# Will this change to a Trainium2 kernel pass its check?

The kernel runs 4 model parts in a row (lintf, samvit, mingru, tinystar) on the 8 cores of one Trainium2 chip. It is written with Tile and Bass and kept as a source tree under src/, which a build step joins into one file. The check builds it, runs it in the instruction-level simulator with the race detector on, and compares the outputs with a reference. The source before the change passes.

## The change

~~~diff
--- a/src/common/consts.py
+++ b/src/common/consts.py
@@ -9,6 +9,7 @@
     ("const", "flag_state", [P, 1], F32),
     ("const", "flag_k", [P, 1], F32),
     ("const", "flag_sums", [P, 1], F32),
+    ("const", "flag_normed", [P, 1], F32),
     ("const", "flag_z", [P, 1], F32),
 ]
 def make(k, s):
--- a/src/common/norm.py
+++ b/src/common/norm.py
@@ -13,11 +13,9 @@
     if who == "act":
         return s.act.activation(out, in_, ACT.Identity, bias=b, scale=g, after=after)
     return s.dve.tensor_scalar(out, in_, g, b, OP.mult, OP.add, after=after)
-def feature_norm(k, s, tag, x, xb, h, kts, width, eps, gain, shift, banks, after, idle=(0, 0, 0)):
+def squares(k, s, tag, x, xb, kts, width, shift, banks, after, idle=(0, 0, 0)):
     _, nd, n = x.shape
-    nk = len(kts)
-    sq, t, rstd = k.t[f"{tag}_sq"], k.t[f"{tag}_t"], k.t[f"{tag}_rstd"]
-    src, m = x, after[0]
+    sq, src, m = k.t[f"{tag}_sq"], x, after[0]
     if shift is not None:
         tot = bank(k, banks[0], [P, n])
         m = mm.chain(s.pe, ((tot, k.t["ones"][:], xb[:, kt, :]) for kt in kts), after=[after[1]])
@@ -29,13 +27,21 @@
     var = bank(k, banks[1], [P, n])
     m = mm.chain(s.pe, ((var, k.t["ones"][:], sq[:, kt, :]) for kt in kts), after=[m], last=[sq])
     mm.idle(k, s, idle[1], idle[2])
+    return centred, m
+def normalize(k, s, tag, x, h, kts, width, eps, gain, shift, banks, after=(None, None)):
+    _, nd, n = x.shape
+    nk = len(kts)
+    t, rstd, src = k.t[f"{tag}_t"], k.t[f"{tag}_rstd"], x if shift is None else k.t[f"{tag}_c"][:]
     for lo, hi in ((0, nd), (nd, nk)):
         if hi > lo:
-            g = s.dve.tensor_tensor(t[:, lo:hi, :], src[:, kts[lo] : kts[lo] + hi - lo, :], vectors.spread(k, gain, lo, hi, n), OP.mult, after=[centred])
-    m = inverse_root(k, s, rstd[:], var, 1.0 / width, eps, [m], last=[k.banks[banks[1]]])
+            g = s.dve.tensor_tensor(t[:, lo:hi, :], src[:, kts[lo] : kts[lo] + hi - lo, :], vectors.spread(k, gain, lo, hi, n), OP.mult, after=[after[0]])
+    m = inverse_root(k, s, rstd[:], bank(k, banks[1], [P, n]), 1.0 / width, eps, [after[1]], last=[k.banks[banks[1]]])
     out = h if shift is None else t
-    m = s.dve.tensor_tensor(out[:, 0:nk, :], t[:, 0:nk, :], spread(rstd[:], nk, n), OP.mult, after=[m, g])
+    m = s.dve.tensor_tensor(out[:, 0:nk, :], t[:, 0:nk, :], spread(rstd[:], nk, n), OP.mult, after=[g, m])
     if shift is not None:
         m = s.dve.tensor_tensor(h[:, 0:nk, :], t[:, 0:nk, :], vectors.spread(k, shift, 0, nk, n), OP.add, after=[m])
     return [m] * nk
+def feature_norm(k, s, tag, x, xb, h, kts, width, eps, gain, shift, banks, after, idle=(0, 0, 0)):
+    marks = squares(k, s, tag, x, xb, kts, width, shift, banks, after, idle)
+    return normalize(k, s, tag, x, h, kts, width, eps, gain, shift, banks, marks)
 
--- a/src/lintf/second.py
+++ b/src/lintf/second.py
@@ -18,6 +18,14 @@
     ready = norm.feature_norm(k, s, "lin", x2[:], x2b[:], k.t["lin_hn"], range(KT), WIDTH, EPS, "lintf_g_m", "lintf_b_m", b["norm"], (xf, xb), idle)
     s.holds(x2, x2b, *(k.t["lin_" + n] for n in ("sq", "c", "t", "rstd", "hn")), k.t["ones"], k.t[EPS], k.t["cols_lintf"])
     return ready
+def norm_piece(k, s, half, first):
+    b, x2, n = plan.REST[half], k.t["lin_x2"], "lin"
+    if first:
+        norm.squares(k, s, n, x2[:], k.t["lin_x2b"][:], range(KT), WIDTH, "lintf_b_m", b["norm"], (None, None))
+        s.holds(x2, k.t["lin_x2b"], k.t["lin_sq"], k.t["lin_c"], k.t["ones"], k.banks[b["norm"][1]])
+    else:
+        norm.normalize(k, s, n, x2[:], k.t["lin_hn"], range(KT), WIDTH, EPS, "lintf_g_m", "lintf_b_m", b["norm"])
+        s.holds(*(k.t["lin_" + n] for n in ("c", "t", "rstd", "hn")), k.t[EPS], k.t["cols_lintf"])
 def up(k, s, ring, ready=(None,) * KT):
     h, hid = k.t["lin_hn"], k.t["lin_hid"]
     w = mm.column_blocks([k.w["lin_up0"], k.w["lin_up1"]], 8)
--- a/src/schedule.py
+++ b/src/schedule.py
@@ -77,9 +77,9 @@
 def first_half_output(k):
     with section(k, "lin_output0") as s:
         lin_second.output(k, s, 0, None)
-def first_half_norm(k):
+def first_half_norm(k, first):
     with section(k, "lin_norm0") as s:
-        lin_second.normed(k, s, 0, None, None)
+        lin_second.norm_piece(k, s, 0, first)
 def first_half_mlp(k):
     with section(k, "lin_mlp0") as s:
         ring = Ring(*lin_plan.REST[0]["ring"])
@@ -114,45 +114,49 @@
         sam_second.up(k, s, "o")
     with section(k, "min_gain") as s:
         stats.fold_gain(k, s, vectors.columns(k, s, "mingru", 0))
+    with section(k, "tin_pair_keys") as s:
+        tin_keys.pair_keys(k, s)
     with section(k, "sam_sums") as s:
         s.raises(k.t["flag_sums"], s.act)
         sam_second.sums(k, s)
     exchange.pair_swap(k, "sums", [(k.t["sam_recv"][:], k.t["sam_send"][:])])
-    take(2, "flag_sums")
+    take(3, "flag_sums")
     with section(k, "sam_own") as s:
         sam_second.own(k, s)
     first_half_output(k)
-    with section(k, "tin_pair_keys") as s:
-        tin_keys.pair_keys(k, s)
+    first_half_norm(k, True)
     tables.use(k, "ln_exp")
 def mingru(k, take):
     with section(k, "sam_finish") as s:
-        stats.normed(k, s, sam_second.finish(k, s, 4))
+        sam_second.finish(k, s, 4)
+    exchange.all_gather(k, "x", k.t["min_x"][:], k.t["sam_y"][:, 0:4, :].rearrange(FLAT), "R p c -> S p R c")
+    with section(k, "min_stats") as s:
+        s.raises(k.t["flag_normed"], s.dve)
+        stats.normed(k, s, None)
     exchange.all_gather(k, "normed", k.t["min_h"][:], k.t["min_sh"][:].rearrange(FLAT), "R p c -> S p R c")
-    exchange.all_gather(k, "x", k.t["min_x"][:], k.t["sam_y"][:, 0:4, :].rearrange(FLAT), "R p c -> S p R c")
-    take(2, "min_h")
-    first_half_norm(k)
+    take(2, "flag_normed", pause=1.5)
+    first_half_norm(k, False)
     tables.use(k, "silu")
-    with section(k, "sam_rows") as s:
-        rows.to_rows(k, s, k.t["sam_y"], k.t["sam_rows"][:], sam_plan.ROWS)
-        s.holds(k.t["sam_y"], k.t["sam_rows"], k.t["ident"])
-    with section(k, "tin_cols") as s:
-        vectors.columns(k, s, "tinystar", 1)
     with section(k, "tin_turn") as s:
         tin_keys.turn(k, s, range(6))
+    with section(k, "tin_cols") as s:
+        vectors.columns(k, s, "tinystar", 4)
+    with section(k, "sam_rows") as s:
+        rows.to_rows(k, s, k.t["sam_y"], k.t["sam_rows"][:], sam_plan.ROWS, copy=s.dve.tensor_copy)
+        s.holds(k.t["sam_y"], k.t["sam_rows"], k.t["ident"])
     with section(k, "min_gates") as s:
         s.raises(k.t["flag_z"], s.dve)
         gates.run(k, s)
     tables.use(k, "gelu")
     exchange.all_to_all(k, "z", k.t["min_z"][:], k.t["min_zs"][:].rearrange(FLAT), "R p (S c) -> S p R c")
-    take(5, "flag_z", pause=1.5)
+    take(4, "flag_z")
     with section(k, "min_own") as s:
         own.run(k, s)
+    with section(k, "tin_pair_values") as s:
+        tin_keys.pair_values(k, s)
     first_half_mlp(k)
     outputs.send(k, "y1")
     outputs.send(k, "y0", 0)
-    with section(k, "tin_pair_values") as s:
-        tin_keys.pair_values(k, s)
     take(2)
     outputs.store(k, "y1")
     outputs.store(k, "y0")
--- a/src/setup.py
+++ b/src/setup.py
@@ -11,9 +11,10 @@
     for half in range(2):
         rows = k.ins["lintf_x"][ds(pid * 64 + half * 512, 64), :]
         k.sp.dma_start(out=k.t["lin_x"][half * 64 : half * 64 + 64, :], in_=rows)
-    take(2)
+    take(1)
+    vectors.load(k, "lintf", k.sp)
+    take(1)
     tables.use(k, "ln_exp")
-    vectors.load(k, "lintf", k.sp)
     sam_bias.load(k, k.sp)
     with section(k, "consts") as s:
         mm.idle(k, s, 18, 0, [consts.make(k, s)])
--- a/src/tinystar/keys.py
+++ b/src/tinystar/keys.py
@@ -15,18 +15,18 @@
     for name in ("q", "kn", "vn"):
         s.pool.memset(k.t["tin_" + name][:], 0.0)
     s.holds(m, *(k.t["tin_" + n] for n in ("q", "kn", "vn")))
-def pair_up(k, s, copy, name, slot):
+def pair_up(k, s, name, slot):
     main = k.w[name].rearrange("p (c a) (j e) -> p c a j e", a=2, e=64)
     dst = slot[:, 0:3840].rearrange("p (c j a e) -> p c j a e", c=PAIRS, j=MAIN, a=2)
     for a in range(2):
-        copy(dst[:, :, :, a, :], main[:, :, a])
+        s.dve.tensor_copy(dst[:, :, :, a, :], main[:, :, a])
     k.w[name + "2"], k.w[name + "2_tail"] = dst, slot[:, 3840:4608].rearrange("p (c e) -> p c e", c=PAIRS)
     s.holds(slot, k.slot_of[name])
     return k.w[name + "2_tail"]
 def pair_keys(k, s):
-    tail = pair_up(k, s, s.act.copy, "tin_k", k.slot_of["lin_wo"])
+    tail = pair_up(k, s, "tin_k", k.slot_of["lin_wo"])
     for a in (0, 64):
-        s.act.copy(tail[:, :, a : a + 64], k.w["tin_k_tail"])
+        s.dve.tensor_copy(tail[:, :, a : a + 64], k.w["tin_k_tail"])
 def turn(k, s, pairs):
     main, tail, kt, tt = k.w["tin_k2"], k.w["tin_k2_tail"], k.t["tin_kt"], k.t["tin_tt"]
     ring = Ring(*plan.TURN)
@@ -35,13 +35,13 @@
         ps = bank(k, b, [P, 6, P], BF)
         tiles = [(ps[:, j, :], main[:, c, j].rearrange("p a e -> p (a e)")) for j in range(MAIN)] + [(ps[:, MAIN, :], tail[:, c, :])]
         m = mm.transposes(s.pe, tiles, k.t["ident"][:], after=credit)
-        copy = (s.dve.tensor_copy, s.act.copy)[c % 2]
+        copy = (s.dve.tensor_copy, s.act.copy)[c % 3 == 1]
         copy(kt[:, c], ps[:, 0:MAIN], after=[m])
         ring.free(b, copy(tt[:, c], ps[:, MAIN]))
     s.holds(kt, tt, k.t["ident"], k.slot_of["lin_wo"], *(k.banks[b] for b in plan.TURN))
 def pair_values(k, s):
-    tail = pair_up(k, s, s.pool.tensor_copy, "tin_v", k.slot_of["tin_k"])
-    s.pool.memset(tail, 0.0)
+    tail = pair_up(k, s, "tin_v", k.slot_of["tin_k"])
+    m = s.dve.memset(tail, 0.0)
     for a in (0, 64):
-        s.pool.tensor_copy(tail[a : a + 64, :, a : a + 64], k.w["tin_v_tail"][a : a + 64])
+        s.dve.tensor_copy(tail[a : a + 64, :, a : a + 64], k.w["tin_v_tail"][a : a + 64], after=[m])
 
~~~

## Review

The diff splits norm.feature_norm into squares and normalize and adds norm_piece in src/lintf/second.py, which calls norm.squares in one section and norm.normalize in another. Which idle counts do the surrounding functions of src/lintf/second.py use, and what did normed pass for the first half before?

~~~text
$ cat -n src/lintf/second.py | sed -n '1,70p'
1	from src.common import gelu, mm, norm, project
2	from src.common.kit import OP, P
3	from src.lintf import plan
4	from src.lintf.config import EPS, HT, KT, N, WIDTH
5	def output(k, s, half, mixed):
6	    b = plan.REST[half]
7	    x, mix, x2, x2b = k.t["lin_x"], k.t["lin_mix"], k.t["lin_x2"], k.t["lin_x2b"]
8	    residual = lambda m: (x[:, m * P : (m + 1) * P], k.t["ident"][:, half * N : half * N + N])
9	    w = mm.column_blocks([k.w["lin_wo"]], KT)
10	    out, m = project.project(k, s, b["out"], w, lambda kt: mix[:, kt, :], KT, KT, N, "lintf_b_o", residual, ready=lambda kt: [mixed])
11	    mm.idle(k, s, half, b["norm"][0])
12	    xb, xf = project.split_sum(k, s, "lin", out, b["out"], [m])
13	    s.holds(x, mix, x2, x2b, k.t["ident"], k.t["vec_lintf"], k.slot_of["lin_wo"])
14	    return xf, xb
15	def normed(k, s, half, xf, xb):
16	    b, x2, x2b = plan.REST[half], k.t["lin_x2"], k.t["lin_x2b"]
17	    idle = (3 * half, 4 * half, b["ring"][0])
18	    ready = norm.feature_norm(k, s, "lin", x2[:], x2b[:], k.t["lin_hn"], range(KT), WIDTH, EPS, "lintf_g_m", "lintf_b_m", b["norm"], (xf, xb), idle)
19	    s.holds(x2, x2b, *(k.t["lin_" + n] for n in ("sq", "c", "t", "rstd", "hn")), k.t["ones"], k.t[EPS], k.t["cols_lintf"])
20	    return ready
21	def up(k, s, ring, ready=(None,) * KT):
22	    h, hid = k.t["lin_hn"], k.t["lin_hid"]
23	    w = mm.column_blocks([k.w["lin_up0"], k.w["lin_up1"]], 8)
24	    marks = gelu.up(k, s, ring, lambda kt: h[:, kt, :], ready, w, KT, HT, N, "lintf_b_mup", hid)
25	    s.holds(h, hid, k.t["ident"], k.t["vec_lintf"], k.slot_of["lin_up0"], k.slot_of["lin_up1"])
26	    return marks
27	def down(k, s, ring, half, xf=None, ready=(None,) * HT):
28	    hid, y = k.t["lin_hid"], k.t[f"lin_y{half}"]
29	    w = mm.row_blocks([k.w["lin_down0"], k.w["lin_down1"]], 8)
30	    for _, b, out, m in gelu.down(k, s, ring, hid, ready, w, HT, KT, N, "lintf_b_mdown"):
31	        m = ring.free(b, s.dve.tensor_tensor(y[:], out, k.t["lin_x2"][:], OP.add, after=[m, xf], last=[k.banks[b]]))
32	    s.holds(hid, y, k.t["lin_x2"], k.t["ident"], k.t["vec_lintf"], k.slot_of["lin_down0"], k.slot_of["lin_down1"])
33	    return m
~~~

src/lintf/second.py:9 and :13 show that output multiplies by k.w lin_wo and holds its slot; normed passed idle with 3*half and 4*half. The diff moves pair_keys, which writes the lin_wo slot, ahead of first_half_output. Hazards: lin_wo overwritten before its read, the norm bank kept live between sections, flag counts of take. What order does src/schedule.py give around the hunks?

~~~text
$ cat -n src/schedule.py | sed -n '20,98p'
20	from src.samvit import project_in
21	from src.samvit import second as sam_second
22	from src.tinystar import attention as tin_attention
23	from src.tinystar import keys as tin_keys
24	from src.tinystar import loads as tin_loads
25	from src.tinystar import plan as tin_plan
26	from src.tinystar import queries
27	from src.tinystar import second as tin_second
28	SLOTS = 16
29	FLAT = "p a b -> p (a b)"
30	ORDER = [*range(16), 0, 6, 7, 8, 9, 10, 11, 12, 13, 1, 2]
31	PLANS = (consts.PLAN, vectors.PLAN, lin_plan.TENSORS, sam_plan.TENSORS, min_plan.TENSORS, tin_plan.TENSORS)
32	def run(tc, ins, outs):
33	    with ExitStack() as es:
34	        k = Kit(tc, ins, outs)
35	        es.enter_context(arena.placed(k, PLANS, SLOTS, min_plan.APART))
36	        k.gathers = outputs.gathers(k)
37	        es.enter_context(exchange.opened(k, k.gathers))
38	        es.enter_context(tc.manual_schedule())
39	        groups = [*lin_loads.loads(ins), *sam_loads.loads(ins), *min_loads.loads(ins), *tin_loads.loads(ins)]
40	        groups[14:14] = [tin_loads.past(ins, "k")]
41	        groups[17:17] = [tin_loads.past(ins, "v")]
42	        take = Stream(k, groups, ORDER).take
43	        setup.first(k, take)
44	        lintf(k, take)
45	        samvit(k, take)
46	        mingru(k, take)
47	        tinystar(k, take)
48	def lintf(k, take):
49	    with section(k, "lin_in") as s:
50	        s.raises(k.t["flag_state"], s.act, s.dve)
51	        state.run(k, s, norm_in.run(k, s, norm_in.stats(k, s)))
52	    exchange.all_gather(k, "state", k.t["lin_parts"][:], k.t["lin_part"][:].rearrange(FLAT), "R p c -> S p R c")
53	    take(7, "flag_state", pause=1.5)
54	    with section(k, "lin_q") as s:
55	        query.run(k, s)
56	    with section(k, "sam_bias_in") as s:
57	        sam_bias.prepare(k, s)
58	    vectors.load(k, "samvit", k.pool)
59	    vectors.load(k, "mingru", k.pool)
60	    setup.zeros(k)
61	    with section(k, "cols_lintf") as s:
62	        vectors.columns(k, s, "lintf", 2)
63	    k.filler = sam_bias.filler(k)
64	    with section(k, "lin_attend1") as s:
65	        x2 = lin_second.output(k, s, 1, mix.mixed(k, s, 1, mix.state(k, s)))
66	        ready = lin_second.normed(k, s, 1, *x2)
67	        tables.use(k, "gelu")
68	        ring = Ring(*lin_plan.REST[1]["ring"])
69	        sam_bias.collect(k, s, ring)
70	        lin_second.down(k, s, ring, 1, x2[0], lin_second.up(k, s, ring, ready))
71	    tables.use(k, "ln_exp")
72	    with section(k, "cols_samvit") as s:
73	        vectors.columns(k, s, "samvit", 3)
74	def first_half_mixed(k):
75	    with section(k, "lin_mixed0") as s:
76	        mix.mixed(k, s, 0)
77	def first_half_output(k):
78	    with section(k, "lin_output0") as s:
79	        lin_second.output(k, s, 0, None)
80	def first_half_norm(k):
81	    with section(k, "lin_norm0") as s:
82	        lin_second.normed(k, s, 0, None, None)
83	def first_half_mlp(k):
84	    with section(k, "lin_mlp0") as s:
85	        ring = Ring(*lin_plan.REST[0]["ring"])
86	        marks = lin_second.up(k, s, ring)
87	        tables.use(k, "ln_exp")
88	        m = lin_second.down(k, s, ring, 0, None, marks)
89	        rows.to_rows(k, s, k.t["lin_y0"], k.t["lin_rows0"][:], lin_plan.REST[0]["rows"], [m])
90	        s.holds(k.t["lin_rows0"])
91	def samvit(k, take):
92	    with section(k, "sam_norm") as s:
93	        project_in.normed(k, s)
94	    with section(k, "sam_k") as s:
95	        s.raises(k.t["flag_k"], s.act)
96	        project_in.keys(k, s)
97	    exchange.pair_swap(k, "k", [(k.t["sam_k"][:, 1], k.t["sam_k"][:, 0])])
98	    take(7, "flag_k")
~~~

src/schedule.py:65-70 shows half 1 calling output early, and :77-79 half 0 calling it in its own section; the loop over loads is Stream with ORDER at :30. Following the hunk that moves tin_pair_keys, where does first_half_output stand against pair_keys?

~~~text
$ cat -n src/schedule.py | sed -n '98,177p'
98	    take(7, "flag_k")
99	    with section(k, "sam_v") as s:
100	        project_in.values(k, s)
101	    exchange.pair_swap(k, "v", [(k.t["sam_v"][64:128, :], k.t["sam_v"][0:64, :])])
102	    with section(k, "sam_q") as s:
103	        project_in.queries(k, s)
104	        rows.to_rows(k, s, k.t["lin_y1"], k.t["lin_rows1"][:], lin_plan.REST[1]["rows"])
105	        s.holds(k.t["lin_rows1"], k.t["lin_y1"])
106	    outputs.send(k, "y0", 1)
107	    vectors.load(k, "tinystar", k.pool)
108	    first_half_mixed(k)
109	    with section(k, "sam_attention") as s:
110	        sam_second.attend(k, s, sam_attention.run(k, s))
111	    exchange.pair_swap(k, "hidden_in", [(k.t["sam_hp"][:], k.t["sam_ho"][:])])
112	    tables.use(k, "gelu")
113	    with section(k, "sam_up_own") as s:
114	        sam_second.up(k, s, "o")
115	    with section(k, "min_gain") as s:
116	        stats.fold_gain(k, s, vectors.columns(k, s, "mingru", 0))
117	    with section(k, "sam_sums") as s:
118	        s.raises(k.t["flag_sums"], s.act)
119	        sam_second.sums(k, s)
120	    exchange.pair_swap(k, "sums", [(k.t["sam_recv"][:], k.t["sam_send"][:])])
121	    take(2, "flag_sums")
122	    with section(k, "sam_own") as s:
123	        sam_second.own(k, s)
124	    first_half_output(k)
125	    with section(k, "tin_pair_keys") as s:
126	        tin_keys.pair_keys(k, s)
127	    tables.use(k, "ln_exp")
128	def mingru(k, take):
129	    with section(k, "sam_finish") as s:
130	        stats.normed(k, s, sam_second.finish(k, s, 4))
131	    exchange.all_gather(k, "normed", k.t["min_h"][:], k.t["min_sh"][:].rearrange(FLAT), "R p c -> S p R c")
132	    exchange.all_gather(k, "x", k.t["min_x"][:], k.t["sam_y"][:, 0:4, :].rearrange(FLAT), "R p c -> S p R c")
133	    take(2, "min_h")
134	    first_half_norm(k)
135	    tables.use(k, "silu")
136	    with section(k, "sam_rows") as s:
137	        rows.to_rows(k, s, k.t["sam_y"], k.t["sam_rows"][:], sam_plan.ROWS)
138	        s.holds(k.t["sam_y"], k.t["sam_rows"], k.t["ident"])
139	    with section(k, "tin_cols") as s:
140	        vectors.columns(k, s, "tinystar", 1)
141	    with section(k, "tin_turn") as s:
142	        tin_keys.turn(k, s, range(6))
143	    with section(k, "min_gates") as s:
144	        s.raises(k.t["flag_z"], s.dve)
145	        gates.run(k, s)
146	    tables.use(k, "gelu")
147	    exchange.all_to_all(k, "z", k.t["min_z"][:], k.t["min_zs"][:].rearrange(FLAT), "R p (S c) -> S p R c")
148	    take(5, "flag_z", pause=1.5)
149	    with section(k, "min_own") as s:
150	        own.run(k, s)
151	    first_half_mlp(k)
152	    outputs.send(k, "y1")
153	    outputs.send(k, "y0", 0)
154	    with section(k, "tin_pair_values") as s:
155	        tin_keys.pair_values(k, s)
156	    take(2)
157	    outputs.store(k, "y1")
158	    outputs.store(k, "y0")
159	    with section(k, "min_attend") as s:
160	        min_second.attend(k, s)
161	    with section(k, "min_mlp") as s:
162	        min_second.mlp(k, s)
163	    tables.use(k, "ln_exp")
164	def tinystar(k, take):
165	    with section(k, "tin_attention") as s:
166	        ready = queries.normed(k, s)
167	        q = queries.spread_heads(k, s, ready)
168	        mk, mv = queries.new_key_value(k, s)
169	        p = tin_attention.probabilities(k, s, tin_attention.maxima(k, s, q, mk))
170	        tin_second.attend(k, s, tin_attention.values(k, s, p, mv))
171	    tables.use(k, "gelu")
172	    exchange.all_gather(k, "step", k.t["tin_hh"][:], k.t["tin_hn"][:].rearrange(FLAT), "R p c -> S p R c")
173	    with section(k, "min_rows") as s:
174	        rows.to_rows(k, s, k.t["min_y"], k.t["min_rows"][:], min_plan.ROWS)
175	        s.holds(k.t["min_y"], k.t["min_rows"], k.t["ident"])
176	    outputs.send(k, "y2")
177	    with section(k, "tin_mlp") as s:
~~~

src/schedule.py:124-126 runs first_half_output before tin_pair_keys; the change puts pair_keys before sam_sums, thus ahead of it. Hazard: slot lin_wo overwritten before project reads it. From the names slot_of and lin_wo: where is the slot of each weight group assigned, and which lines in src/ touch lin_wo?

~~~text
$ grep -rnE 'slot_of\b.*=|slot_of = |lin_wo|class Stream|def section|def holds|def raises|flag_sums|flag_z|def past' src
src/tinystar/loads.py:6:def past(ins, c):
src/tinystar/keys.py:27:    tail = pair_up(k, s, s.act.copy, "tin_k", k.slot_of["lin_wo"])
src/tinystar/keys.py:41:    s.holds(kt, tt, k.t["ident"], k.slot_of["lin_wo"], *(k.banks[b] for b in plan.TURN))
src/schedule.py:118:        s.raises(k.t["flag_sums"], s.act)
src/schedule.py:121:    take(2, "flag_sums")
src/schedule.py:144:        s.raises(k.t["flag_z"], s.dve)
src/schedule.py:148:    take(5, "flag_z", pause=1.5)
src/common/section.py:29:    def holds(self, *tensors):
src/common/section.py:31:    def raises(self, flag, *lanes):
src/common/section.py:42:def section(k, name):
src/common/kit.py:13:        self.t, self.banks, self.w, self.slot_of, self.filler = {}, [], {}, {}, None
src/common/stream.py:21:class Stream:
src/common/stream.py:36:                k.w[name], k.slot_of[name] = view, slot
src/common/consts.py:11:    ("const", "flag_sums", [P, 1], F32),
src/common/consts.py:12:    ("const", "flag_z", [P, 1], F32),
src/lintf/loads.py:4:    yield [("lin_wq", cols(ins["lintf_w_q"])), ("lin_wo", cols(ins["lintf_w_o"]))]
src/lintf/second.py:9:    w = mm.column_blocks([k.w["lin_wo"]], KT)
src/lintf/second.py:13:    s.holds(x, mix, x2, x2b, k.t["ident"], k.t["vec_lintf"], k.slot_of["lin_wo"])
~~~

The grep points to src/common/stream.py:36, where k.w and k.slot_of get view and slot together, and to src/lintf/loads.py:4 for lin_wo, named once. Is the view of lin_wo the very bytes of the slot, and at which offset?

~~~text
$ cat -n src/common/stream.py | sed -n '1,60p'
1	from math import prod
2	from src.common.arena import SLOT
3	from src.common.kit import P
4	RUN = 1024
5	SEMS = 4
6	PATTERNS = {1: ("p (a) -> p a",), 2: ("p (a b) -> p a b",), 3: ("p (a b c) -> p a b c",)}
7	def whole(src, *shape):
8	    return [(lambda v: v, src)], shape
9	def strips(run, src, *shape):
10	    n = shape[-1]
11	    return [(lambda v, c=c: v[:, :, c : min(c + run, n)], src[:, :, c : min(c + run, n)]) for c in range(0, n, run)], shape
12	def cols(w, lo=0, hi=None, run=RUN):
13	    hi = w.shape[1] if hi is None else hi
14	    return strips(run, w[:, lo:hi].rearrange("(k p) n -> p k n", p=P), w.shape[0] // P, hi - lo)
15	def rows(w, lo, hi):
16	    return strips(RUN, w[lo * P : hi * P, :].rearrange("(k p) n -> p k n", p=P), hi - lo, w.shape[1])
17	def side_by_side(*ws):
18	    kk, n = ws[0].shape
19	    pieces = [(lambda v, i=i: v[:, :, i, :], w[:, :].rearrange("(k p) n -> p k n", p=P)) for i, w in enumerate(ws)]
20	    return pieces, (kk // P, len(ws), n)
21	class Stream:
22	    def __init__(self, k, groups, order):
23	        self.k, self.groups, self.order, self.next = k, list(groups), order, 0
24	        self.sems = [k.tc.alloc_semaphore(f"load{i}") for i in range(SEMS)]
25	        self.gates = k.tc.alloc_semaphore("gate")
26	    def load(self):
27	        k, i, group, sem = self.k, self.order[self.next], self.groups[self.next], self.sems[self.next % SEMS]
28	        slot, at, n, done = k.slots[i], 0, 0, {}
29	        with k.tc.tile_critical(name=f"load{self.next}", done=done):
30	            for name, (pieces, shape) in group:
31	                size = prod(shape)
32	                view = slot[:, at : at + size].rearrange(*PATTERNS[len(shape)], **dict(zip("abc", shape)))
33	                for select, src in pieces:
34	                    k.sp.dma_start(out=select(view), in_=src).then_inc(sem, 16)
35	                    n += 16
36	                k.w[name], k.slot_of[name] = view, slot
37	                at += size
38	            assert at <= SLOT, group
39	            done[(sem, n)] = [slot[:]]
40	        self.next += 1
41	    def gate(self, names, sent=False, pause=0):
42	        k, ts = self.k, [self.k.t[name][:] for name in names]
43	        with k.tc.tile_critical(name=f"gate{self.next}", done={(self.gates, 1): ts}):
44	            (k.sp.clobber_nop if sent else k.sp.keepalive_nop)([k.sp.lower_ap(t) for t in ts])
45	            if pause:
46	                k.sp.nop(cycle_cnt=int(pause * 1200))
47	            k.sp.nop().then_inc(self.gates, 1)
48	    def take(self, n, *names, sent=False, pause=0):
49	        if names:
50	            self.gate(names, sent, pause)
51	        for _ in range(n):
52	            self.load()
~~~

The grep also printed src/common/section.py:29, :31 and :42 for holds, raises and section. Does a section order its work against another section that holds the same slot, so that the write by pair_keys and the later read in lin_output0 are ordered rather than racing?

~~~text
$ cat -n src/common/section.py | sed -n '1,62p'
1	from contextlib import contextmanager
2	NAMES = ("pe", "act", "dve", "pool")
3	class Lane:
4	    def __init__(self, name, engine, sem, done):
5	        self.engine, self.sem, self.done, self.n, self.passed = engine, sem, done, 0, {}
6	        self.serial = name == "pool"
7	    def wait(self, *marks):
8	        for lane, n in sorted(filter(None, marks), key=lambda m: m[0] is not self):
9	            if self.passed.get(id(lane), 0) < n:
10	                self.engine.wait_ge(lane.sem, n)
11	                self.passed[id(lane)] = n
12	    def count(self, inst, last=()):
13	        inst.then_inc(self.sem, 1)
14	        self.n += 1
15	        if last:
16	            self.done.setdefault((self.sem, self.n), []).extend(t[:] for t in last)
17	        return self, self.n
18	    def __getattr__(self, name):
19	        call = getattr(self.engine, name)
20	        def counted(*args, after=(), last=(), **kw):
21	            self.wait(*after, (self, self.n) if self.serial else None)
22	            return self.count(call(*args, **kw), last)
23	        return counted
24	class Section:
25	    def __init__(self, k):
26	        self.done, self.held, self.flags = {}, [], []
27	        self.lanes = [Lane(n, getattr(k, n), k.sems[n], self.done) for n in NAMES]
28	        self.pe, self.act, self.dve, self.pool = self.lanes
29	    def holds(self, *tensors):
30	        self.held += [t[:] for t in tensors]
31	    def raises(self, flag, *lanes):
32	        for lane in lanes:
33	            lane.engine.clobber_nop([lane.engine.lower_ap(flag[:])])
34	        self.flags += [(lane, flag) for lane in lanes]
35	    def close(self):
36	        for lane in self.lanes:
37	            if lane.n:
38	                self.done.setdefault((lane.sem, lane.n), []).extend(self.held)
39	        for lane, flag in self.flags:
40	            self.done.setdefault((lane.sem, lane.n), []).append(flag[:])
41	@contextmanager
42	def section(k, name):
43	    s = Section(k)
44	    with k.tc.tile_critical(name=name, done=s.done):
45	        yield s
46	        s.close()
~~~

src/common/stream.py:28-37 packs the views of one group back to back in one slot, and src/common/section.py:29-38 completes held tensors at the end of a section. The offset of lin_wo follows lin_wq in the group at src/lintf/loads.py:4. In which order do the weights come?

~~~text
$ cat -n src/lintf/loads.py | sed -n '1,30p'
1	from src.common.stream import cols, rows
2	def loads(ins):
3	    yield [("lin_wk", cols(ins["lintf_w_k"])), ("lin_wv", cols(ins["lintf_w_v"]))]
4	    yield [("lin_wq", cols(ins["lintf_w_q"])), ("lin_wo", cols(ins["lintf_w_o"]))]
5	    for i in range(2):
6	        yield [(f"lin_up{i}", cols(ins["lintf_w_mup"], i * 1024, i * 1024 + 1024))]
7	    for i in range(2):
8	        yield [(f"lin_down{i}", rows(ins["lintf_w_mdown"], i * 8, i * 8 + 8))]
~~~

src/lintf/loads.py:4 puts lin_wq ahead of lin_wo in the second group, and ORDER at src/schedule.py:30 gives that load slot 1. Which widths in the configs, and SLOT, decide whether elements 0 to 4608 cover lin_wo, and where do the plans name the banks for norm?

~~~text
$ grep -rnE '^(WIDTH|KT|HT|N|P|SLOT|PAIRS|MAIN|EPS)\b|^[A-Z, ]*(WIDTH|KT)\b.*=|SLOT =|"norm"|^(REST|TURN|SUMS|OWN|FINISH|NORM|COLS|STATS|BANKS|ROWS)\b|APART' src
src/tinystar/config.py:1:N = 12
src/tinystar/config.py:2:PAIRS = 6
src/tinystar/config.py:3:WIDTH = 768
src/tinystar/config.py:4:KT = 6
src/tinystar/config.py:7:HT = 3
src/tinystar/config.py:8:EPS = "eps5"
src/tinystar/config.py:11:MAIN = 5
src/tinystar/plan.py:38:TURN = (1, 2)
src/samvit/bias.py:8:ROWS = SHIFTS * HEADS
src/samvit/config.py:1:N = 64
src/samvit/config.py:2:WIDTH = 768
src/samvit/config.py:3:KT = 6
src/samvit/config.py:5:HT = 12
src/samvit/config.py:6:EPS = "eps6"
src/schedule.py:35:        es.enter_context(arena.placed(k, PLANS, SLOTS, min_plan.APART))
src/common/kit.py:7:P = 128
src/common/arena.py:5:SLOT = 4608
src/common/vectors.py:4:ROWS = {
src/mingru/config.py:3:N = 40
src/mingru/config.py:5:WIDTH = 512
src/mingru/config.py:6:KT = 4
src/mingru/config.py:8:HT = 12
src/mingru/config.py:9:EPS = "eps6"
src/mingru/plan.py:29:APART = [(("lin_x2", "lin_hn", "lin_hid", "lin_y0"), ("min_own", "min_zs")), (("lin_x2", "lin_hn"), ("min_th", "min_feed", "min_side", "min_keep", "min_shut", "min_trail"))]
src/mingru/plan.py:30:STATS = 3
src/lintf/config.py:1:N = 64
src/lintf/config.py:2:WIDTH = 512
src/lintf/config.py:3:KT = 4
src/lintf/config.py:4:HT = 16
src/lintf/config.py:5:EPS = "eps5"
src/lintf/plan.py:33:REST = {
src/lintf/second.py:11:    mm.idle(k, s, half, b["norm"][0])
src/lintf/second.py:18:    ready = norm.feature_norm(k, s, "lin", x2[:], x2b[:], k.t["lin_hn"], range(KT), WIDTH, EPS, "lintf_g_m", "lintf_b_m", b["norm"], (xf, xb), idle)
~~~

SLOT is 4608 at src/common/arena.py:5, and in the diff pair_up writes 0:3840 and pair_keys the tail 3840:4608, together the whole slot, so lin_wo at 2048 to 4096 likely goes. The grep named src/lintf/plan.py:33 for the norm banks but not their numbers. Which banks and which tile regions does that plan give the half-0 norm?

~~~text
$ cat -n src/lintf/plan.py | sed -n '1,45p'
1	from src.common.kit import BF, F32, P
2	TENSORS = [
3	    ("even", "lin_x", [P, 512], BF),
4	    ("even", "lin_st", [P, 6], F32),
5	    ("even", "lin_mv", [P, 2], F32),
6	    ("even", "lin_rs", [P, 1], F32),
7	    ("even", "lin_xn", [P, 512], BF),
8	    ("even", "lin_h", [P, 4, P], BF),
9	    ("even", "lin_min", [P, 512], F32),
10	    ("even", "lin_k", [P, 512], BF),
11	    ("even", "lin_v", [P, 4, 129], BF),
12	    ("even", "lin_part", [P, 4, 65], BF),
13	    ("recv", "lin_parts", [P, 8, 260], BF),
14	    ("even", "lin_q", [P, 4, P], BF),
15	    ("even", "lin_sbd", [P, 4, P], BF),
16	    ("even", "lin_ksum", [P, 4, 1], F32),
17	    ("even", "lin_qk", [P, 4, 64], BF),
18	    ("even", "lin_r", [P, 4, 64], F32, "lin_xn"),
19	    ("even", "lin_mix", [P, 4, 64], BF),
20	    ("even", "lin_x2", [P, 4, 64], F32),
21	    ("even", "lin_x2b", [P, 4, 64], BF, "lin_xn"),
22	    ("even", "lin_sq", [P, 4, 64], BF),
23	    ("even", "lin_c", [P, 4, 64], F32, "lin_k"),
24	    ("even", "lin_t", [P, 4, 64], F32, "lin_v"),
25	    ("even", "lin_rstd", [P, 64], F32, "lin_part"),
26	    ("even", "lin_hn", [P, 4, 64], BF),
27	    ("even", "lin_hid", [P, 16, 64], BF, "lin_min"),
28	    ("even", "lin_y0", [P, 4, 64], BF),
29	    ("even", "lin_y1", [P, 4, 64], BF),
30	    ("even", "lin_rows1", [64, 512], BF, "lin_h"),
31	]
32	TP, COLS, K, V, STATE, Q, TOTAL = (0, 1, 4, 5), 7, 2, 3, (4, 5), 6, 7
33	REST = {
34	    1: dict(den=0, num=1, out=2, norm=(3, 4), ring=(7, 5, 6), rows=0),
35	    0: dict(den=0, num=1, out=2, norm=(3, 0), ring=(1, 2, 3), rows=0),
36	}
~~~

SLOT also pointed to src/common/arena.py, which places the tiles named by the plans. Does the arena fix one address per tile for the whole kernel, or can lin_c, which squares writes before sam_finish and normalize reads after it, lie on bytes that another plan's tile takes meanwhile?

~~~text
$ cat -n src/common/arena.py | sed -n '1,60p'
1	from contextlib import contextmanager
2	from src.common.kit import BF, F32, P
3	PRIVATE = ("const", "recv", "keys")
4	SHARED = ("even", "odd")
5	SLOT = 4608
6	def size_of(shape, dtype):
7	    n = 4 if dtype == F32 else 2
8	    for s in shape[1:]:
9	        n *= s
10	    return (n + 31) // 32 * 32
11	def layout(plans, slots):
12	    end = {r: 0 for r in PRIVATE + SHARED}
13	    spots = {}
14	    for plan in plans:
15	        at = {r: end[r] if r in PRIVATE else 0 for r in end}
16	        for region, name, shape, dtype, *over in plan:
17	            assert name not in spots, name
18	            if over:
19	                spots[name] = spots[over[0]]
20	                continue
21	            spots[name] = (region, at[region])
22	            at[region] += size_of(shape, dtype)
23	        for r in end:
24	            end[r] = max(end[r], at[r])
25	    base, total = {}, slots * SLOT * 2
26	    for r in PRIVATE + SHARED:
27	        base[r], total = total, total + end[r]
28	    return {name: base[region] + at for name, (region, at) in spots.items()}, total
29	def check_apart(plans, spots, apart):
30	    size = {name: size_of(shape, dtype) for plan in plans for _, name, shape, dtype, *_ in plan}
31	    for ones, others in apart:
32	        for a in ones:
33	            for b in others:
34	                assert spots[a] + size[a] <= spots[b] or spots[b] + size[b] <= spots[a], (a, b)
35	@contextmanager
36	def placed(k, plans, slots, apart=()):
37	    nc = k.nc
38	    spots, total = layout(plans, slots)
39	    check_apart(plans, spots, apart)
40	    with nc.sbuf_tensor("arena", [P, total // 2], BF) as arena:
41	        base = nc.lookup_mloc(arena).addr
42	        for plan in plans:
43	            for _, name, shape, dtype, *_ in plan:
44	                k.t[name] = nc.alloc_sbuf_tensor_at(name, list(shape), dtype, offset=base + spots[name])
45	        k.slots = [nc.alloc_sbuf_tensor_at(f"slot{i}", [P, SLOT], BF, offset=base + i * SLOT * 2) for i in range(slots)]
46	        k.banks = [nc.alloc_psum_tensor(f"bank{i}", [P, 512], F32) for i in range(8)]
47	        yield
48	def bank(k, i, shape, dtype=F32, base=0):
49	    n = 1
50	    for s in shape[1:]:
51	        n *= s
52	    ap = k.banks[i][:, :]
53	    if dtype == BF:
54	        ap = ap.bitcast(BF)
55	    ap = ap[base : base + shape[0], 0:n]
56	    if len(shape) == 3:
57	        ap = ap.rearrange("p (a b) -> p a b", a=shape[1])
58	    return ap
~~~

The diff keeps the variance bank live from first_half_norm(k, True) across the sam_finish and min_stats sections until norm_piece runs normalize. Which banks do the samvit second and plan files name, so that sam_finish can be compared with the norm pair?

~~~text
$ grep -rnE 'bank\(k, |STATS|banks\[|plan\.(FINISH|OWN|SUMS|DOWN|ROWS|UP|BANKS)|Ring\(|^[A-Z_]+ = \(?\(?[0-7]|^def (finish|own|sums|fold_gain|normed|project)' src
src/outputs.py:19:def finish(k):
src/tinystar/queries.py:6:def normed(k, s):
src/tinystar/queries.py:15:    mq = s.dve.tensor_scalar_mul(qs[:], out, SCALE, after=[m], last=[k.banks[plan.Q]])
src/tinystar/queries.py:16:    sw = bank(k, plan.SWAP, [P, KT, N])
src/tinystar/queries.py:24:    s.holds(h, qs, q, k.t["swap"], k.t["ident"], k.t["vec_tinystar"], k.slot_of["tin_wq"], k.banks[plan.SWAP])
src/tinystar/queries.py:28:    kp, vp = bank(k, plan.KN, [P, N]), bank(k, plan.VN, [N, P])
src/tinystar/queries.py:30:    mk = s.act.copy(kn[:, 0:N], kp, after=[m], last=[k.banks[plan.KN]])
src/tinystar/config.py:1:N = 12
src/tinystar/config.py:2:PAIRS = 6
src/tinystar/config.py:3:WIDTH = 768
src/tinystar/config.py:4:KT = 6
src/tinystar/config.py:5:FOLD = (0, 1, 2, 3, 0, 1)
src/tinystar/config.py:6:FROM = 28
src/tinystar/config.py:7:HT = 3
src/tinystar/config.py:9:SCALE = 0.125
src/tinystar/config.py:11:MAIN = 5
src/tinystar/plan.py:38:TURN = (1, 2)
src/tinystar/plan.py:39:NORM_A = (0, 1)
src/tinystar/attention.py:6:TILES = (3, 3, 1)
src/tinystar/attention.py:9:    out = bank(k, plan.S[g], [P, TILES[g], 144])
src/tinystar/attention.py:32:    tp = bank(k, plan.MAX, [72, 2, P], BF)
src/tinystar/attention.py:37:    s.holds(m1, m2, m3, mx, d, k.banks[plan.MAX])
src/tinystar/attention.py:45:    s.holds(p, *(k.t["tin_" + n] for n in ("kt", "tt", "q", "kn", "masks")), *(k.banks[b] for b in plan.S))
src/tinystar/attention.py:50:    out = bank(k, plan.MIX, [P, 144])
src/tinystar/attention.py:62:    across = bank(k, plan.ACROSS, [P, KT, PAIRS])
src/tinystar/attention.py:68:    s.holds(vn, rinv, mix, tmp, p, k.t["ones"], k.t["swap"], k.slot_of["tin_k"], *(k.banks[b] for b in (plan.MIX, plan.ACROSS)))
src/tinystar/keys.py:32:    ring = Ring(*plan.TURN)
src/tinystar/keys.py:35:        ps = bank(k, b, [P, 6, P], BF)
src/tinystar/keys.py:41:    s.holds(kt, tt, k.t["ident"], k.slot_of["lin_wo"], *(k.banks[b] for b in plan.TURN))
src/tinystar/second.py:19:    ring = Ring(*plan.MLP)
src/tinystar/second.py:24:        ring.free(b, next(copies)(dst, out.rearrange("p m (r c) -> p m r c", c=N), after=[m], last=[k.banks[b]]))
src/tinystar/second.py:26:def finish(k, s):
src/tinystar/second.py:28:    out = bank(k, plan.SUM, [P, KT * N])
src/tinystar/second.py:31:    m = s.dve.tensor_tensor(y[:].rearrange("p a b -> p (a b)"), out, x2[:].rearrange("p a b -> p (a b)"), OP.add, after=[m], last=[k.banks[plan.SUM]])
src/samvit/project_in.py:6:def normed(k, s):
src/samvit/project_in.py:13:    s.act.copy(k_all[:, 0], out, after=[m], last=[k.banks[plan.K], k_all])
src/samvit/project_in.py:19:        out = bank(k, b, [N, 384])
src/samvit/project_in.py:22:        (s.dve.tensor_copy, s.act.copy)[g](v_all[0:N, at], out, after=[m], last=[k.banks[plan.V[g]], v_all])
src/samvit/project_in.py:29:    s.holds(h, q, k.t["ident"], k.t["vec_samvit"], k.slot_of["sam_wq"], k.banks[plan.Q])
src/samvit/bias.py:9:PAD = 56
(135 lines in all)
~~~

src/common/arena.py:14-23 starts each plan's shared region at 0, so lin and other even tiles can share bytes; src/lintf/plan.py:35 gives norm banks 3 and 0; the cut grep did not show the banks of sam_finish, which stays open. Which even tiles of src/mingru/plan.py, whose APART covers no lin_c, lie on lin_c, 5216 to 6240 of even?

~~~text
$ cat -n src/mingru/plan.py | sed -n '1,40p'
1	from src.common.kit import BF, F32, P
2	TENSORS = [
3	    ("recv", "min_h", [P, 8, 256], BF),
4	    ("recv", "min_x", [P, 8, 256], BF),
5	    ("odd", "min_sh", [P, 4, 64], BF),
6	    ("odd", "min_srs", [P, 64], F32),
7	    ("recv", "min_z", [P, 8, 40], BF),
8	    ("odd", "min_ssq", [P, 4, 64], BF),
9	    ("even", "min_own", [P, 4, 40], BF),
10	    ("const", "min_halfb", [P, 1], F32),
11	    ("even", "min_th", [P, 320], F32),
12	    ("even", "min_feed", [P, 320], F32),
13	    ("even", "min_side", [P, 320], F32),
14	    ("even", "min_keep", [P, 320], F32),
15	    ("even", "min_shut", [P, 320], F32),
16	    ("even", "min_trail", [P, 320], F32),
17	    ("even", "min_zs", [P, 8, 40], BF),
18	    ("even", "min_x2", [P, 4, 40], F32),
19	    ("even", "min_x2b", [P, 4, 40], BF),
20	    ("even", "min_sq", [P, 4, 40], BF),
21	    ("even", "min_t", [P, 4, 40], F32),
22	    ("even", "min_rstd", [P, 40], F32),
23	    ("even", "min_hm", [P, 4, 40], BF),
24	    ("even", "min_act", [P, 12, 40], F32, "min_th"),
25	    ("even", "min_hid", [P, 12, 40], BF, "min_keep"),
26	    ("even", "min_y", [P, 4, 40], BF),
27	    ("even", "min_rows", [40, 512], BF),
28	]
29	APART = [(("lin_x2", "lin_hn", "lin_hid", "lin_y0"), ("min_own", "min_zs")), (("lin_x2", "lin_hn"), ("min_th", "min_feed", "min_side", "min_keep", "min_shut", "min_trail"))]
30	STATS = 3
31	F, U, Y = 4, 5, 6
32	OUT, NORM = 7, (None, 0)
33	GATE, UP, DOWN, ROWS = 1, 2, 3, 4
~~~

src/mingru/plan.py:5-8 puts min_sh, min_srs and min_ssq in odd, so they miss lin_c; its even tiles from min_own on do not name min_stats, but their writers were not read. STATS is bank 3, the kept variance bank is 0; the banks of sam_finish stay open. Does the check return wrong values from the early overwrite of lin_wo?

## Verdict

1. The change moves tin_pair_keys from behind first_half_output (src/schedule.py:124-126) to before sam_sums.
2. pair_up and pair_keys write k.slot_of["lin_wo"]: elements 0:3840 and the tail 3840:4608. SLOT is 4608 (src/common/arena.py:5), so the whole slot is rewritten.
3. src/lintf/loads.py:4 packs lin_wq and lin_wo in one group; src/common/stream.py:32-36 makes their views parts of that slot. The grep shows lin_wo loaded at that one place, so nothing restores it.
4. src/lintf/second.py:9-10 builds w from k.w["lin_wo"] and multiplies mix by it. Half 1 does so early (src/schedule.py:65), but half 0 at :124. In that order half 0 came before the overwrite; now half 0 multiplies by paired tinystar keys.
5. Both sections hold that slot (second.py:13, pair_up in the diff), and src/common/section.py:29-38 completes held tensors per section. The accesses are therefore likely ordered, without a race, and the bytes are written and in the same tensor. lin_x2 of half 0, then lin_y0, come out wrong.
6. Split norm: bank 0 (src/lintf/plan.py:35) keeps the variance until normalize. STATS is bank 3 (src/mingru/plan.py:30), but the banks of sam_finish were not read: open. lin_c is in even; min_sh, min_srs and min_ssq are in odd (src/mingru/plan.py:5-8). Tiles of sam_finish were not read: open.
7. Earlier slot loads from take(3) were not followed to their readers: open.
Step 4 weighs most: wrong values.

Forecast: wrong values.

## The check

~~~text
tile_stack_lintf_samvit_mingru_tinystar.py: 50 modules, 1580 lines
Relative error of output 0 in the simulator: 2.198e+00
Relative error of output 1 in the simulator: 3.557e-03
Relative error of output 2 in the simulator: 4.698e-03
Relative error of output 3 in the simulator: 5.228e-03
E   AssertionError: relative error 2.198399e+00 > 2e-2 in output 0
E   assert 2.1983989822888037 < 0.02
1 failed
~~~

## Finding the cause

The check failed with relative error 2.198399 in output 0 and small errors in outputs 1 to 3, which matches the lin_wo overwrite but not alone: the variance bank 0 and lin_c also feed that output. Following the open points on sam_finish, which banks and regions does src/samvit/plan.py, reached from sam_plan in src/schedule.py, give its tiles?

~~~text
$ cat -n src/samvit/plan.py | sed -n '1,60p'
1	from src.common.kit import BF, F32, P
2	TENSORS = [
3	    ("odd", "sam_pb", [P, 6, P], BF),
4	    ("odd", "sam_h", [P, 6, 64], BF),
5	    ("recv", "sam_k", [P, 2, 6, 64], BF),
6	    ("recv", "sam_v", [P, 768], BF),
7	    ("odd", "sam_q", [P, 6, P], BF),
8	    ("odd", "sam_mx", [P, 6], F32),
9	    ("odd", "sam_p", [P, 6, P], BF),
10	    ("odd", "sam_pt", [P, 6, P], BF),
11	    ("odd", "sam_hido", [P, 12, 64], BF, "sam_p"),
12	    ("odd", "sam_hidp", [P, 12, 64], BF, "sam_pt"),
13	    ("odd", "sam_bsels", [96, 6, 184], BF, "sam_p"),
14	    ("odd", "sam_rinv", [P, 6, 64], F32),
15	    ("odd", "sam_t", [P, 6, 64], F32, "sam_rinv"),
16	    ("odd", "sam_brow", [96, 256], BF, "sam_rinv"),
17	    ("odd", "sam_mix", [P, 6, 64], BF),
18	    ("odd", "sam_send", [P, 6, 64], BF, "sam_mix"),
19	    ("odd", "sam_bwin", [96, 2, 120], BF, "sam_mix"),
20	    ("odd", "sam_x2", [P, 6, 64], F32),
21	    ("odd", "sam_a_c", [P, 4, 64], F32, "sam_x2"),
22	    ("odd", "sam_bsel", [96, 184], F32, "sam_x2"),
23	    ("odd", "sam_x2b", [P, 6, 64], BF),
24	    ("odd", "sam_a_sq", [P, 4, 64], BF, "sam_x2b"),
25	    ("odd", "sam_sq", [P, 6, 64], BF),
26	    ("odd", "sam_c", [P, 6, 64], F32),
27	    ("odd", "sam_a_t", [P, 6, 64], F32, "sam_c"),
28	    ("odd", "sam_own", [P, 6, 64], F32, "sam_c"),
29	    ("odd", "sam_rstd", [P, 64], F32),
30	    ("odd", "sam_bpair", [96, 6], F32, "sam_rstd"),
31	    ("odd", "sam_a_rstd", [P, 64], F32, "sam_rstd"),
32	    ("odd", "min_xt", [P, 4, 320], BF, "sam_x2"),
33	    ("recv", "sam_ho", [P, 6, 64], BF),
34	    ("recv", "sam_hp", [P, 6, 64], BF),
35	    ("recv", "sam_recv", [P, 6, 64], BF),
36	    ("odd", "sam_y", [P, 6, 64], BF),
37	    ("odd", "sam_rows", [64, 768], BF, "sam_q"),
38	    ("odd", "lin_rows0", [64, 512], BF, "sam_pt"),
39	]
40	BIAS = (5, 6)
41	NORM_A, K, V, Q = (4, 5), 6, (7, 4), 5
42	S, PT, DEN, MIX = (6, 7), (4, 5), 0, 1
43	OUT, NORM_M = 2, (3, 0)
44	MLP, ROWS = (4, 5, 6, 7, 1), 2
45	UP = {"o": (4, 5, 6), "p": (7, 1, 4)}
46	DOWN = {"p": (5, 6), "o": (7, 1)}
~~~

The assertion names output 0 alone, and the sections between the two halves of the norm can still spoil bank 0. From sam_second in src/schedule.py: which tiles and banks do own, sums and finish of src/samvit/second.py write, and on which engines, finish being the one of them that runs between squares and normalize?

~~~text
$ cat -n src/samvit/second.py | sed -n '1,75p'
1	from src.common import gelu, mm, norm, project
2	from src.common.kit import OP
3	from src.common.ring import Ring
4	from src.samvit import plan
5	from src.samvit.config import EPS, FOLD, HT, KT, N, WIDTH
6	def attend(k, s, mixed):
7	    y, mix, x2, x2b, h = (k.t[n] for n in ("lin_y1", "sam_mix", "sam_x2", "sam_x2b", "sam_ho"))
8	    residual = lambda m: (k.t["ident"][:], y[:, FOLD[m], :])
9	    w = mm.column_blocks([k.w["sam_wo"]], KT)
10	    out, m = project.project(k, s, plan.OUT, w, lambda kt: mix[:, kt, :], KT, KT, N, "samvit_b_o", residual, ready=lambda kt: [mixed])
11	    xb, xf = project.split_sum(k, s, "sam", out, plan.OUT, [m])
12	    idle = (3, 4, plan.MLP[0])
13	    norm.feature_norm(k, s, "sam", x2[:], x2b[:], h, range(KT), WIDTH, EPS, "samvit_g_m", "samvit_b_m", plan.NORM_M, (xf, xb), idle)
14	    s.holds(y, mix, x2, x2b, h, *(k.t["sam_" + n] for n in ("sq", "c", "t", "rstd")), k.slot_of["sam_wo"])
15	    s.holds(*(k.t[n] for n in ("ident", "ones", EPS, "vec_samvit", "cols_samvit")))
16	def up(k, s, who):
17	    h, hid = k.t["sam_h" + who], k.t["sam_hid" + who]
18	    w = mm.column_blocks([k.w["sam_up0"], k.w["sam_up1"]], 6)
19	    ring = Ring(*plan.UP[who])
20	    s.holds(h, hid, k.t["ident"], k.t["vec_samvit"], k.slot_of["sam_up0"], k.slot_of["sam_up1"])
21	    return gelu.up(k, s, ring, lambda kt: h[:, kt, :], [None] * KT, w, KT, HT, N, "samvit_b_up", hid, per=4)
22	def down(k, s, who, ready, bias=None):
23	    s.holds(k.t["sam_hid" + who], k.slot_of["sam_down0"], k.slot_of["sam_down1"])
24	    w = mm.row_blocks([k.w["sam_down0"], k.w["sam_down1"]], 6)
25	    return gelu.down(k, s, Ring(*plan.DOWN[who]), k.t["sam_hid" + who], ready, w, HT, KT, N, bias, parts=2)
26	def sums(k, s):
27	    for lo, b, out, m in down(k, s, "p", up(k, s, "p")):
28	        s.act.copy(k.t["sam_send"][:, lo : lo + KT // 2, :], out, after=[m], last=[k.t["sam_send"], k.banks[b]])
29	def own(k, s):
30	    for lo, b, out, m in down(k, s, "o", [None] * HT, "samvit_b_down"):
31	        at = slice(lo, lo + KT // 2)
32	        s.dve.tensor_tensor(k.t["sam_own"][:, at, :], out, k.t["sam_x2"][:, at, :], OP.add, after=[m], last=[k.banks[b]])
33	    s.holds(k.t["sam_own"], k.t["sam_x2"], k.t["ident"], k.t["vec_samvit"])
34	def finish(k, s, first):
35	    y, own, recv = k.t["sam_y"], k.t["sam_own"], k.t["sam_recv"]
36	    marks = [s.dve.tensor_tensor(y[:, at, :], own[:, at, :], recv[:, at, :], OP.add) for at in (slice(0, first), slice(first, KT))]
37	    s.holds(y, own, recv)
38	    return marks[0]
~~~

src/mingru/plan.py:30 gave STATS as bank 3, and the norm pair of half 0 is banks 3 and 0. From the call stats.normed in the min_stats hunk: which banks, tiles and engines do the functions of the mingru stats file use, to see that bank 0 and the lin tiles stay untouched?

~~~text
$ grep -rnE . src/mingru/stats.py
1:from src.common import mm, norm, vectors
2:from src.common.arena import bank
3:from src.common.kit import ACT, OP, P
4:from src.mingru import plan
5:from src.mingru.config import EPS, KT, WIDTH
6:def fold_gain(k, s, cols):
7:    w = k.w["min_w3"]
8:    for kt in range(KT):
9:        s.dve.tensor_scalar(w[:, kt], w[:, kt], vectors.column(k, "mingru_g_a", kt), None, OP.mult, after=[cols])
10:    s.dve.tensor_scalar(k.t["min_halfb"][:], vectors.column(k, "mingru_b_f"), 1.5, 0.5, OP.add, OP.mult)
11:    s.holds(k.slot_of["min_w3"], k.t["min_halfb"], k.t["cols_mingru"])
12:def normed(k, s, m):
13:    x, sq, rs, sh = k.t["sam_y"][:, 0:KT, :], k.t["min_ssq"], k.t["min_srs"], k.t["min_sh"]
14:    m = s.act.activation(sq[:], x, ACT.Square, after=[m])
15:    var = bank(k, plan.STATS, [P, 64])
16:    m = mm.chain(s.pe, ((var, k.t["ones"][:], sq[:, kt, :]) for kt in range(KT)), after=[m])
17:    m = norm.inverse_root(k, s, rs[:], var, 1.0 / WIDTH, EPS, [m], last=[k.banks[plan.STATS]])
18:    m = s.dve.tensor_tensor(sh[:], x, norm.spread(rs[:], KT, 64), OP.mult, after=[m])
19:    s.holds(k.t["sam_y"], sq, rs, sh, k.t["ones"], k.t[EPS])
20:    return m
~~~

sam finish at src/samvit/second.py:34-38 uses DVE on sam_y, sam_own and sam_recv and no bank; min_stats uses bank 3 (src/mingru/stats.py:15), so bank 0 stays untouched there; the tiles that sam finish and stats.normed write lie in odd, so lin_c, which lies in even, stays untouched too. From the norm hunk: how do squares and normalize now guard bank 3, bank 0 and the order of their steps?

~~~text
$ cat -n src/common/norm.py | sed -n '1,48p'
1	from src.common import mm, vectors
2	from src.common.arena import bank
3	from src.common.kit import ACT, OP, P
4	def spread(ap, n, m):
5	    return ap.unsqueeze(1).broadcast_to([P, n, m])
6	def inverse_root(k, s, out, var, scale, eps, after, last=()):
7	    m = s.act.activation(out, var, ACT.Ln, bias=k.t[eps][:], scale=scale, after=after, last=last)
8	    return s.act.activation(out, out, ACT.Exp, scale=-0.5, after=[m])
9	def reciprocal(k, s, out, in_, eps, after, last=()):
10	    m = s.act.activation(out, in_, ACT.Ln, bias=k.t[eps][:] if eps else 0.0, after=after, last=last)
11	    return s.act.activation(out, out, ACT.Exp, scale=-1.0, after=[m])
12	def affine(s, who, out, in_, g, b, after):
13	    if who == "act":
14	        return s.act.activation(out, in_, ACT.Identity, bias=b, scale=g, after=after)
15	    return s.dve.tensor_scalar(out, in_, g, b, OP.mult, OP.add, after=after)
16	def squares(k, s, tag, x, xb, kts, width, shift, banks, after, idle=(0, 0, 0)):
17	    _, nd, n = x.shape
18	    sq, src, m = k.t[f"{tag}_sq"], x, after[0]
19	    if shift is not None:
20	        tot = bank(k, banks[0], [P, n])
21	        m = mm.chain(s.pe, ((tot, k.t["ones"][:], xb[:, kt, :]) for kt in kts), after=[after[1]])
22	        src = k.t[f"{tag}_c"][:]
23	        m = s.dve.scalar_tensor_tensor(src, spread(tot, nd, n), -1.0 / width, x, OP.mult, OP.add, after=[m, after[0]], last=[k.banks[banks[0]]])
24	        mm.idle(k, s, idle[0], banks[1])
25	    centred = m
26	    m = s.act.activation(sq[:], src, ACT.Square, after=[m])
27	    var = bank(k, banks[1], [P, n])
28	    m = mm.chain(s.pe, ((var, k.t["ones"][:], sq[:, kt, :]) for kt in kts), after=[m], last=[sq])
29	    mm.idle(k, s, idle[1], idle[2])
30	    return centred, m
31	def normalize(k, s, tag, x, h, kts, width, eps, gain, shift, banks, after=(None, None)):
32	    _, nd, n = x.shape
33	    nk = len(kts)
34	    t, rstd, src = k.t[f"{tag}_t"], k.t[f"{tag}_rstd"], x if shift is None else k.t[f"{tag}_c"][:]
35	    for lo, hi in ((0, nd), (nd, nk)):
36	        if hi > lo:
37	            g = s.dve.tensor_tensor(t[:, lo:hi, :], src[:, kts[lo] : kts[lo] + hi - lo, :], vectors.spread(k, gain, lo, hi, n), OP.mult, after=[after[0]])
38	    m = inverse_root(k, s, rstd[:], bank(k, banks[1], [P, n]), 1.0 / width, eps, [after[1]], last=[k.banks[banks[1]]])
39	    out = h if shift is None else t
40	    m = s.dve.tensor_tensor(out[:, 0:nk, :], t[:, 0:nk, :], spread(rstd[:], nk, n), OP.mult, after=[g, m])
41	    if shift is not None:
42	        m = s.dve.tensor_tensor(h[:, 0:nk, :], t[:, 0:nk, :], vectors.spread(k, shift, 0, nk, n), OP.add, after=[m])
43	    return [m] * nk
44	def feature_norm(k, s, tag, x, xb, h, kts, width, eps, gain, shift, banks, after, idle=(0, 0, 0)):
45	    marks = squares(k, s, tag, x, xb, kts, width, shift, banks, after, idle)
46	    return normalize(k, s, tag, x, h, kts, width, eps, gain, shift, banks, marks)
~~~

The failing output is number 0. From the moved tin_pair_keys hunk: what is the exact text and order of lines around sam_sums, first_half_output and first_half_norm in the changed src/schedule.py, and where does a later step first need tin_k2?

~~~text
$ cat -n src/schedule.py | sed -n '109,165p'
109	    with section(k, "sam_attention") as s:
110	        sam_second.attend(k, s, sam_attention.run(k, s))
111	    exchange.pair_swap(k, "hidden_in", [(k.t["sam_hp"][:], k.t["sam_ho"][:])])
112	    tables.use(k, "gelu")
113	    with section(k, "sam_up_own") as s:
114	        sam_second.up(k, s, "o")
115	    with section(k, "min_gain") as s:
116	        stats.fold_gain(k, s, vectors.columns(k, s, "mingru", 0))
117	    with section(k, "tin_pair_keys") as s:
118	        tin_keys.pair_keys(k, s)
119	    with section(k, "sam_sums") as s:
120	        s.raises(k.t["flag_sums"], s.act)
121	        sam_second.sums(k, s)
122	    exchange.pair_swap(k, "sums", [(k.t["sam_recv"][:], k.t["sam_send"][:])])
123	    take(3, "flag_sums")
124	    with section(k, "sam_own") as s:
125	        sam_second.own(k, s)
126	    first_half_output(k)
127	    first_half_norm(k, True)
128	    tables.use(k, "ln_exp")
129	def mingru(k, take):
130	    with section(k, "sam_finish") as s:
131	        sam_second.finish(k, s, 4)
132	    exchange.all_gather(k, "x", k.t["min_x"][:], k.t["sam_y"][:, 0:4, :].rearrange(FLAT), "R p c -> S p R c")
133	    with section(k, "min_stats") as s:
134	        s.raises(k.t["flag_normed"], s.dve)
135	        stats.normed(k, s, None)
136	    exchange.all_gather(k, "normed", k.t["min_h"][:], k.t["min_sh"][:].rearrange(FLAT), "R p c -> S p R c")
137	    take(2, "flag_normed", pause=1.5)
138	    first_half_norm(k, False)
139	    tables.use(k, "silu")
140	    with section(k, "tin_turn") as s:
141	        tin_keys.turn(k, s, range(6))
142	    with section(k, "tin_cols") as s:
143	        vectors.columns(k, s, "tinystar", 4)
144	    with section(k, "sam_rows") as s:
145	        rows.to_rows(k, s, k.t["sam_y"], k.t["sam_rows"][:], sam_plan.ROWS, copy=s.dve.tensor_copy)
146	        s.holds(k.t["sam_y"], k.t["sam_rows"], k.t["ident"])
147	    with section(k, "min_gates") as s:
148	        s.raises(k.t["flag_z"], s.dve)
149	        gates.run(k, s)
150	    tables.use(k, "gelu")
151	    exchange.all_to_all(k, "z", k.t["min_z"][:], k.t["min_zs"][:].rearrange(FLAT), "R p (S c) -> S p R c")
152	    take(4, "flag_z")
153	    with section(k, "min_own") as s:
154	        own.run(k, s)
155	    with section(k, "tin_pair_values") as s:
156	        tin_keys.pair_values(k, s)
157	    first_half_mlp(k)
158	    outputs.send(k, "y1")
159	    outputs.send(k, "y0", 0)
160	    take(2)
161	    outputs.store(k, "y1")
162	    outputs.store(k, "y0")
163	    with section(k, "min_attend") as s:
164	        min_second.attend(k, s)
165	    with section(k, "min_mlp") as s:
~~~

src/common/norm.py:20-30 and :38 show squares leaving the variance in bank 0, which min_stats (bank 3) and sam finish do not write; tin_turn at src/schedule.py:140 comes later and uses tin_k2. What remains is pair_keys at :117 ahead of first_half_output at :126. Does the check pass with pair_keys behind the first norm piece?

The check names relative error 2.198399 in output 0 and small errors in the other three. The change placed the tin_pair_keys section at src/schedule.py:117-118, ahead of first_half_output at :126. pair_keys writes elements 0:3840 and 3840:4608 of the slot of lin_wo, the whole SLOT of 4608, while output at src/lintf/second.py:9-10 takes its weights from k.w["lin_wo"], a view of that slot (src/common/stream.py:32-36). Half 1 had read them at src/schedule.py:65; half 0 then multiplied by tinystar keys and put the result in lin_x2, from which lin_y0 comes. Before the change, first_half_output stood ahead of pair_keys. tin_turn at :140-141 still takes the paired keys later, so they may be paired behind the output.

~~~diff
--- a/src/schedule.py
+++ b/src/schedule.py
@@ -114,8 +114,6 @@
         sam_second.up(k, s, "o")
     with section(k, "min_gain") as s:
         stats.fold_gain(k, s, vectors.columns(k, s, "mingru", 0))
-    with section(k, "tin_pair_keys") as s:
-        tin_keys.pair_keys(k, s)
     with section(k, "sam_sums") as s:
         s.raises(k.t["flag_sums"], s.act)
         sam_second.sums(k, s)
@@ -125,6 +123,8 @@
         sam_second.own(k, s)
     first_half_output(k)
     first_half_norm(k, True)
+    with section(k, "tin_pair_keys") as s:
+        tin_keys.pair_keys(k, s)
     tables.use(k, "ln_exp")
 def mingru(k, take):
     with section(k, "sam_finish") as s:
~~~

The check likely passes: first_half_output reads lin_wo before pair_keys overwrites the slot, so output 0 should fall below 2e-2 like the other three outputs. The split norm, the DVE copies and the moved takes stay as the change set them.

~~~text
tile_stack_lintf_samvit_mingru_tinystar.py: 50 modules, 1580 lines
Relative error of output 0 in the simulator: 2.576e-03
Relative error of output 1 in the simulator: 3.557e-03
Relative error of output 2 in the simulator: 4.698e-03
Relative error of output 3 in the simulator: 5.228e-03
1 passed
~~~

The fix was run again with one part left out at a time (lines of the changed kernel):
- src/schedule.py:117: needed; without it: E   AssertionError: relative error 2.198399e+00 > 2e-2 in output 0
- src/schedule.py:128: needed; without it: E   KeyError: 'tin_k2'

## Why

The change placed the tin_pair_keys section ahead of first_half_output in src/schedule.py. pair_keys fills elements 0:4608 of the slot of lin_wo, the whole SLOT of src/common/arena.py:5, while output in src/lintf/second.py:9-10 multiplies by k.w["lin_wo"], a view of that slot (src/common/stream.py:32-36). Half 0 therefore used tinystar keys as weights, and output 0 failed with relative error 2.198399. Moving the section behind first_half_norm(k, True), with the rest of the change kept, brought output 0 to 2.576e-03 and passed; with the earlier copy of the section left in as well, the error of 2.198399 returned.

In these runs, pairing the keys into the slot of lin_wo before first_half_output read those weights failed, and pairing them only after that read, but before tin_turn, held.

Read before the verdict: src/lintf/second.py:1-70, src/schedule.py:20-98, src/schedule.py:98-177, src/common/stream.py:1-60, src/common/section.py:1-62, src/lintf/loads.py:1-30, src/lintf/plan.py:1-45, src/common/arena.py:1-60, src/mingru/plan.py:1-40.
